# Will this change to a Trainium2 kernel pass its check?

The kernel runs 4 model parts in a row (lintf, samvit, mingru, tinystar) on the 8 cores of one Trainium2 chip. It is written with Tile and Bass and kept as a source tree under src/, which a build step joins into one file. The check builds it, runs it in the instruction-level simulator with the race detector on, and compares the outputs with a reference. The source before the change passes.

## The change

~~~diff
--- a/src/common/env.py
+++ b/src/common/env.py
@@ -12,6 +12,7 @@
     stream: Any = None
     shared: Any = None
     vectors_used: int = 0
+    split: Any = None
     y0: Any = None
     y1: Any = None
     y2: Any = None
--- a/src/common/exchange.py
+++ b/src/common/exchange.py
@@ -23,6 +23,13 @@
         inc = self.cc.remote_dma_broadcast_einops(dst, src, remote_sem=sem, repeat=pattern)
         self.cc.wait_inc(sem, inc, acquire=[dst])
         return self.cc.last_trigger
+    def gather_from(self, senders, dst_of, src, dst):
+        sem, last = self.slots.pop(0), None
+        for arm in self.env.tc.SwitchCoreId([POOL], n=ARMS):
+            me = rank_of(arm)
+            for r in range(CORES) if me in senders else ():
+                self.cc.remote_dma(dst_of(me), src, remote_sem=sem, **route(arm, (me + r) % CORES))
+            self.cc.wait_inc(sem, sum(engines_to(arm, me, r) for r in senders), acquire=[dst])
     def scatter_all(self, dst, src, pattern):
         sem = self.slots.pop(0)
         inc = self.cc.remote_dma_broadcast_einops(dst, src, remote_sem=sem, rearrange=pattern)
--- a/src/common/mm.py
+++ b/src/common/mm.py
@@ -1,3 +1,4 @@
+from src.common.types import ALU
 def contract(env, out, steps, opened=False, last=True):
     done = []
     for i, (lhs, rhs) in enumerate(steps):
@@ -9,6 +10,15 @@
     env.nc.tensor.matmul(
         out, lhsT=env.const.ident[0:n, 0:n], rhs=x, start=False, stop=late, skip_group_check=late
     )
+def split_rows(env, tenant, tag, ps, first, width):
+    nc, (rows, n) = env.nc, ps.shape
+    key = tenant.name + tag
+    if first == 0:
+        env.split[key] = [tenant.tile(f"{tag}_{part}", [rows, width]) for part in ("hi", "lo")]
+    hi, lo = (tile[:, first : first + n] for tile in env.split[key])
+    nc.scalar.copy(out=hi, in_=ps)
+    nc.vector.tensor_tensor(out=lo, in0=ps, in1=hi, op=ALU.subtract)
+    return env.split[key]
 def columns_of(env, ps, weight, moving, first=0, halves=1):
     blocks, kt = ps.shape[1], weight.shape[1]
     for i in range(blocks):
--- a/src/lintf/mlp.py
+++ b/src/lintf/mlp.py
@@ -1,34 +1,36 @@
-from src.common.mm import columns_of, contract
+from src.common.mm import add_rows, columns_of, contract, split_rows
 from src.common.norms import layer_norm
 from src.common.turn import normed_columns
-from src.common.types import ACT, ALU, F32, P
+from src.common.types import ACT, P
 from src.lintf import config as c
 def open_banks(env, plan):
     plan.ps_up = [env.arena.bank(bank, [P, c.CHUNK, c.ROWS]) for bank in c.BANKS["up"]]
     plan.ps_y = env.arena.bank(c.BANKS["y"], [c.ROWS, c.D])
-    plan.vec.open_rows(plan.ps_y[:], "b_mdown")
     for j, ps in enumerate(plan.ps_up):
         plan.vec.open_columns(ps[:], "b_mup", j * c.CHUNK)
+    plan.vec.open_rows(plan.ps_y[:], "b_mdown")
 def normed(env, plan):
     xn = layer_norm(env, plan.t, "m", [(0, plan.ps_o[:])], c.EPS, c.D)
-    plan.x1 = plan.t.tile("x1", [c.ROWS, c.D], F32)
-    open_banks(env, plan)
     plan.hm = plan.t.tile("hm", [P, c.KT, c.ROWS])
     normed_columns(
         env, c.BANKS["turn_m"], xn, lambda k: plan.hm[:, k, :], plan.vec, "g_m", "b_m", c.KT, runs=True
     )
-    env.nc.scalar.copy(out=plan.x1[:], in_=plan.ps_o[:])
+    open_banks(env, plan)
+    plan.x1 = split_rows(env, plan.t, "x1", plan.ps_o[:], 0, c.D)
 def mlp(env, plan):
     nc = env.nc
     hid = plan.t.tile("hid", [P, c.HT, c.ROWS])
     def down(j):
         steps = [(hid[:, j * c.CHUNK + i, :], plan.down[j][:, i, :]) for i in range(c.CHUNK)]
         contract(env, plan.ps_y[:], steps, opened=True, last=j == len(plan.down) - 1)
+    for part in plan.x1:
+        add_rows(env, plan.ps_y[:], part[:])
     for j, ps in enumerate(plan.ps_up):
         columns_of(env, ps, plan.up, lambda k: plan.hm[:, k, :], first=j * c.CHUNK)
         nc.scalar.activation(out=hid[:, j * c.CHUNK : (j + 1) * c.CHUNK, :], in_=ps[:], func=ACT.Gelu_apprx_tanh)
         if j:
             down(j - 1)
     down(len(plan.ps_up) - 1)
-    nc.vector.tensor_tensor(out=env.y0[:], in0=plan.ps_y[:], in1=plan.x1[:], op=ALU.add)
+def round_out(env, plan):
+    env.nc.scalar.copy(out=env.y0[:], in_=plan.ps_y[:])
 
--- a/src/lintf/qkv.py
+++ b/src/lintf/qkv.py
@@ -24,10 +24,10 @@
     contract(env, plan.ps_v[:], [(plan.h[:, k, :], w["w_v"][:, k, :]) for k in range(c.KT)], opened=True)
     plan.k = t.tile("k", [c.ROWS, c.D])
     plan.low, plan.exp = t.tile("low", [P, c.D]), t.tile("exp", [P, c.D])
+    env.nc.scalar.copy(out=plan.v[:, :, 0 : c.E], in_=plan.ps_v[:].rearrange("p (h e) -> p h e", e=c.E))
     for a in (0, c.D // 2):
         half = slice(a, a + c.D // 2)
         elu_plus_one(env, plan.k[:, half], plan.ps_k[:, half], plan.low[:, half], plan.exp[:, half])
-    env.nc.scalar.copy(out=plan.v[:, :, 0 : c.E], in_=plan.ps_v[:].rearrange("p (h e) -> p h e", e=c.E))
 def queries(env, plan):
     columns_of(env, plan.ps_q, plan.weights["w_q"], lambda k: plan.h[:, k, :])
     plan.q = plan.t.tile("q", [P, c.KT, c.ROWS])
--- a/src/mingru/gates.py
+++ b/src/mingru/gates.py
@@ -4,15 +4,18 @@
 from src.common.turn import normed_columns
 from src.common.types import ACT, ALU, F32, P
 from src.mingru import config as c
-def share_rows(env, plan):
-    xn = rms_norm(env, plan.t, "a", env.y1[:, 0 : c.D], c.EPS)
+def share_rows(env, plan, x):
+    xn = rms_norm(env, plan.t, "a", x, c.EPS)
     own = plan.t.tile("h_own", [P, c.KT, c.BLOCK])
     normed_columns(env, c.BANKS["turn_a"], xn, lambda k: own[:, k, :], plan.vec, "g_a", None, c.KT, runs=True)
     plan.h = env.shared["mg_h"]
-    sent = env.ex.gather_all(plan.h[:], own[:].rearrange("p k t -> p (k t)"), "R p f -> S p R f")
+    sent = env.ex.gather_from(
+        range(c.BLOCKS), lambda r: plan.h[:, r, :], own[:].rearrange("p k t -> p (k t)"), plan.h[:]
+    )
+    return sent
+def hand_rows(env, plan):
     plan.x = env.shared["mg_x"]
     env.ex.hand_rows(plan.x, env.y1[:, 0 : c.D], lambda r: r * c.BLOCK if r < c.BLOCKS else c.ROWS, c.BLOCK, c.PARTS)
-    return sent
 def gates(env, plan):
     nc, t = env.nc, plan.t
     half = t.tile("half", [P, 1], F32)
--- a/src/mingru/mlp.py
+++ b/src/mingru/mlp.py
@@ -1,5 +1,5 @@
 from src.common.act import twice_silu
-from src.common.mm import add_rows, contract
+from src.common.mm import add_rows, contract, split_rows
 from src.common.norms import rms_norm
 from src.common.turn import normed_columns
 from src.common.types import ALU, F32, P
@@ -16,8 +16,7 @@
     xn = rms_norm(env, t, "m", plan.ps_o[:], c.EPS)
     h = t.tile("hm", [P, c.KT, c.SLOT])
     normed_columns(env, c.BANKS["turn_m"], xn, lambda k: h[:, k, :], plan.vec, "g_m", None, c.KT, runs=True)
-    plan.x1 = t.tile("x1", [c.SLOT, c.D], F32)
-    nc.scalar.copy(out=plan.x1[:], in_=plan.ps_o[:])
+    plan.x1 = split_rows(env, t, "x1", plan.ps_o[:], 0, c.D)
     hid = t.tile("hid", [P, c.HT, c.SLOT])
     shape = [P, c.GROUP, c.SLOT]
     for j in range(c.HT // c.GROUP):
@@ -35,9 +34,13 @@
             out=hid[:, j * c.GROUP : (j + 1) * c.GROUP, :], in0=twice[:], scalar=0.5, in1=both[1][:],
             op0=ALU.mult, op1=ALU.mult,
         )
-    y = env.arena.bank(c.BANKS["down"], [c.SLOT, c.D])
-    contract(env, y[:], [(hid[:, m, :], plan.down[m // c.GROUP][:, m % c.GROUP, :]) for m in range(c.HT)])
-    nc.vector.tensor_tensor(out=env.y2[:], in0=y[:], in1=plan.x1[:], op=ALU.add)
+    y = plan.ps_y = env.arena.bank(c.BANKS["down"], [c.SLOT, c.D])
+    for i, part in enumerate(plan.x1):
+        ident = env.const.ident[0 : c.SLOT, 0 : c.SLOT]
+        nc.tensor.matmul(y[:], lhsT=ident, rhs=part[:], start=i == 0, stop=False)
+    contract(env, y[:], [(hid[:, m, :], plan.down[m // c.GROUP][:, m % c.GROUP, :]) for m in range(c.HT)], opened=True)
+def round_out(env, plan):
+    env.nc.scalar.copy(out=env.y2[:], in_=plan.ps_y[:])
 def send_out(env, plan):
     rows = env.shared["mg_out"]
     pieces = [
--- a/src/samvit/mlp.py
+++ b/src/samvit/mlp.py
@@ -1,7 +1,7 @@
-from src.common.mm import add_rows, columns_of, contract
+from src.common.mm import add_rows, columns_of, contract, split_rows
 from src.common.norms import layer_norm
 from src.common.turn import normed_columns
-from src.common.types import ACT, ALU, F32, P
+from src.common.types import ACT, P
 from src.samvit import config as c
 OWN, OTHER = slice(0, c.ROWS), slice(c.ROWS, 2 * c.ROWS)
 def open_pair_sums(env, plan, banks, bias):
@@ -31,9 +31,8 @@
     plan.hm = env.shared["sv_hm"]
     last = normed_columns(env, c.BANKS["turn_m"], xn, lambda k: plan.hm[:, 0, k, :], plan.vec, "g_m", "b_m", c.KT)
     env.ex.swap([(plan.hm[:, 1, :, :], plan.hm[:, 0, :, :])])
-    plan.x1 = plan.t.tile("x1", [c.ROWS, c.D], F32)
     for first, ps in parts:
-        env.nc.scalar.copy(out=plan.x1[:, first : first + ps.shape[1]], in_=ps)
+        plan.x1 = split_rows(env, plan.t, "x1", ps, first, c.D)
     return last
 def open_banks(env, plan):
     plan.ps_up = [env.arena.bank(bank, [P, c.CHUNK, P]) for bank in c.BANKS["up"]]
@@ -48,13 +47,16 @@
         nc.scalar.activation(out=hid[:, j * c.CHUNK : (j + 1) * c.CHUNK, :], in_=ps[:], func=ACT.Gelu_apprx_tanh)
     def steps(a, z):
         return [(hid[:, m, :], plan.down[m // c.CHUNK][:, m % c.CHUNK, a:z]) for m in range(c.HT)]
-    last = send_sums(env, plan, plan.ps_y, "y", steps)
-    plan.own = t.tile("own", [c.ROWS, c.D], F32)
     for ps, (a, z) in zip(plan.ps_y, c.WIDE):
-        nc.vector.tensor_tensor(out=plan.own[:, a:z], in0=ps[OWN, :], in1=plan.x1[:, a:z], op=ALU.add)
-    return last
+        for part in plan.x1:
+            add_rows(env, ps[OWN, :], part[:, a:z])
+    return send_sums(env, plan, plan.ps_y, "y", steps)
 def finish(env, plan):
-    env.nc.vector.tensor_tensor(out=env.y1[:], in0=plan.own[:], in1=plan.got[:], op=ALU.add)
+    for ps, (a, z) in zip(plan.ps_y, c.WIDE):
+        add_rows(env, ps[OWN, :], plan.got[:, a:z], late=True)
+def round_out(env, plan):
+    for ps, (a, z) in zip(plan.ps_y, c.WIDE):
+        env.nc.vector.tensor_copy(out=env.y1[:, a:z], in_=ps[OWN, :])
 def send_out(env, plan):
     rows = env.shared["sv_out"]
     env.ex.to_root("sv", [(lambda r: rows[r * c.ROWS : (r + 1) * c.ROWS, :], env.y1[:])])
--- a/src/samvit/qkv.py
+++ b/src/samvit/qkv.py
@@ -12,8 +12,8 @@
     vec.open_columns(plan.ps_k[:], "b_k")
     vec.open_columns(plan.ps_q[:], "b_q")
     vec.open_rows(plan.ps_v[:], "b_v")
-def normed(env, plan):
-    xn = layer_norm(env, plan.t, "a", [(0, env.y0[0 : c.ROWS, :])], c.EPS, c.SRC, c.STATS, c.REPEAT)
+def normed(env, plan, x):
+    xn = layer_norm(env, plan.t, "a", [(0, x)], c.EPS, c.SRC, c.STATS, c.REPEAT)
     plan.h = env.shared["sv_ha"]
     last = normed_columns(
         env, c.BANKS["turn_a"], xn, lambda k: plan.h[:, 0, k, :], plan.vec, "g_a", "b_a", 4, again=((4, 0), (5, 1))
--- a/src/schedule.py
+++ b/src/schedule.py
@@ -55,6 +55,7 @@
     env.y2 = h.keep("y2", [mg.SLOT, mg.D])
 def run(env):
     hand_over(env)
+    env.split = {}
     with by_hand(env), env.tc.collective(replica_groups=GROUP, shared_outs=env.shared.remote(), sems=SLOTS) as cc:
         env.ex = Exchange(env, cc)
         env.stream = Stream(env, 8)
@@ -67,97 +68,106 @@
     a.load_x(env)
     stream.run(a.first.loads)
     a.vec.clear()
-    up = a.up_loads(env)
-    stream.run(a.attention_loads(env) + up[:1])
+    stream.run(a.attention_loads(env))
     env.const = Consts(env, ts.ROWS)
     a.clear(env)
     load_table(env, ACT.Exp)
     for p in (b, d):
         p.vec.clear()
-    warm(env, 6, 10)
+    warm(env, 6, 8)
     a.first.widen()
+    lf_qkv.normed(env, a)
     lf_qkv.open_banks(env, a)
-    lf_qkv.normed(env, a)
     lf_qkv.keys_values(env, a)
     lf_state.part(env, a)
     sent = lf_state.share(env, a)
-    stream.run(up[1:] + a.down_loads(env), after=sent)
+    stream.run(a.up_loads(env) + a.down_loads(env), after=sent)
     b.load_bias(env)
     stream.run(b.vec.loads + b.attention_loads(env))
     env.const.later(env)
     lf_qkv.queries(env, a)
     lf_mix.open_bank(env, a)
+    warm(env, 6, 12)
     lf_state.total(env, a)
     lf_mix.mix(env, a)
     lf_mix.project(env, a)
     load_table(env, ACT.Gelu_apprx_tanh)
     a.vec.widen()
+    warm(env, 6, 8)
     lf_mlp.normed(env, a)
     lf_mlp.mlp(env, a)
-    b.vec.turn(sv.BANKS["vec"])
 def samvit(env, a, b, d):
     stream, g = env.stream, Mingru(env)
     g.vec.clear()
-    sv_qkv.open_banks(env, b)
-    last = sv_qkv.normed(env, b)
-    stream.run(b.up_loads(env), after=last)
+    b.vec.turn(sv.BANKS["vec"])
+    last = sv_qkv.normed(env, b, a.ps_y[0 : sv.ROWS, :])
+    lf_mlp.round_out(env, a)
+    stream.run(b.up_loads(env) + (down := b.down_loads(env))[:4], after=last)
     load_table(env, ACT.Exp)
     lf_out.send_out(env, a)
+    sv_qkv.open_banks(env, b)
     sv_attn.open_scores(env, b)
+    warm(env, 3, 6)
     sv_qkv.heads(env, b)
     sv_attn.scores(env, b)
     sv_attn.weights(env, b)
     sv_mlp.open_projection(env, b)
     sv_attn.mix(env, b)
     last = sv_mlp.project(env, b)
-    down = b.down_loads(env)
-    stream.run(down[:3], after=last)
+    stream.run(down[4:], after=last)
     load_table(env, ACT.Gelu_apprx_tanh)
     last = sv_mlp.share_normed(env, b)
-    stream.run(down[3:] + g.loads(env), after=last)
+    stream.run(g.loads(env) + d.cache_loads(env, "k_past"), after=last)
     sv_mlp.open_banks(env, b)
+    warm(env, 3, 8)
     last = sv_mlp.mlp(env, b)
-    stream.run(d.vec.loads + d.cache_loads(env, "k_past"), after=last)
+    mlp = g.mlp_loads(env)
+    stream.run(d.vec.loads + mlp[:1], after=last)
     sv_mlp.finish(env, b)
-    mingru(env, b, g, d)
-def mingru(env, b, g, d):
+    mingru(env, b, g, d, mlp)
+def mingru(env, b, g, d, mlp):
     stream = env.stream
     g.vec.turn(mg.BANKS["vec"])
     g.vec.widen()
-    sent = mg_gates.share_rows(env, g)
-    mlp = g.mlp_loads(env)
-    stream.run(mlp[:1], after=sent)
+    last = mg_gates.share_rows(env, g, b.ps_y[0][0 : mg.BLOCK, :])
+    sv_mlp.round_out(env, b)
+    stream.run(mlp[1:3], after=last)
+    mg_gates.hand_rows(env, g)
     sv_mlp.send_out(env, b)
+    warm(env, 2, 10)
     mg_gates.gates(env, g)
     sent = mg_gates.recur(env, g)
     d.place_weights(env)
-    stream.run(mlp[1:], after=sent)
-    stream.run(d.loads(env, ("w_k", "w_v", "w_q")) + d.cache_loads(env, "v_past") + d.loads(env, ("w_o", "w_up", "w_down")))
+    stream.run(mlp[3:], after=sent)
+    stream.run(d.loads(env, ("w_q", "w_k", "w_v")) + d.cache_loads(env, "v_past") + d.loads(env, ("w_o", "w_up", "w_down")))
     d.vec.turn(ts.BANKS["vec"])
     d.vec.widen()
     ts_cache.turn_keys(env, d, range(ts.DUOS))
     mg_mlp.open_projection(env, g)
     mg_mlp.project(env, g)
+    warm(env, 0, 8)
     mg_mlp.mlp(env, g)
     tinystar(env, g, d)
 def tinystar(env, g, d):
-    ts_qkv.open_banks(env, d)
-    ts_qkv.normed(env, d)
+    ts_qkv.normed(env, d, g.ps_y[0 : ts.ROWS, :])
+    mg_mlp.round_out(env, g)
     load_table(env, ACT.Exp)
     mg_mlp.send_out(env, g)
+    ts_qkv.open_banks(env, d)
+    ts_qkv.queries(env, d)
     ts_qkv.new_entries(env, d)
-    ts_qkv.queries(env, d)
     ts_cache.order_values(env, d)
     ts_attn.scores(env, d)
     ts_attn.weights(env, d)
+    ts_mlp.open_projection(env, d)
     ts_attn.mix(env, d)
-    ts_mlp.open_projection(env, d)
     ts_mlp.project(env, d)
     load_table(env, ACT.Gelu_apprx_tanh)
     ts_mlp.share_normed(env, d)
     ts_mlp.open_banks(env, d)
     for store in (lf_out.store, sv_mlp.store, mg_mlp.store):
         store(env)
+    warm(env, 0, 8)
     ts_mlp.mlp(env, d)
     ts_mlp.finish(env, d)
     ts_mlp.send_out(env, d)
--- a/src/tinystar/attn.py
+++ b/src/tinystar/attn.py
@@ -14,12 +14,15 @@
 def weights(env, plan):
     nc, t = env.nc, plan.t
     plan.pt = t.tile("pt", [P, c.CHUNKS, c.DUOS * c.LANES])
-    for i, (ps, (first, n)) in enumerate(zip(plan.s, SETS)):
+    parts = []
+    for i, (ps, (_, n)) in enumerate(zip(plan.s, SETS)):
         rows = n * c.LANES
         low = t.tile(f"low{i}", [rows, 1], F32)
         nc.vector.tensor_reduce(out=low[:], in_=ps[:], axis=FREE, op=ALU.max, negate=True)
         p, total = t.tile(f"p{i}", [rows, c.KEYS]), t.tile(f"total{i}", [rows, 1], F32)
         nc.scalar.activation(out=p[:], in_=ps[:], func=ACT.Exp, bias=low[:], accum_out=total[:])
+        parts.append((p, total, rows))
+    for i, ((p, total, rows), (first, n)) in enumerate(zip(parts, SETS)):
         nc.vector.reciprocal(out=total[:], in_=total[:])
         nc.vector.tensor_scalar(out=p[:], in0=p[:], scalar1=total[:], scalar2=None, op0=ALU.mult)
         turned = env.arena.bank(c.BANKS["pt"][i], [P, c.CHUNKS, rows], BF16)
--- a/src/tinystar/qkv.py
+++ b/src/tinystar/qkv.py
@@ -9,8 +9,7 @@
     plan.ps_q = [env.arena.bank(bank, [c.ROWS, z - a]) for bank, (a, z) in zip(c.BANKS["q"], c.WIDE)]
     for ps, (a, _) in zip(plan.ps_q, c.WIDE):
         vec.open_rows(ps[:], "b_q", a)
-def normed(env, plan):
-    x = env.y2[0 : c.ROWS, :]
+def normed(env, plan, x):
     parts = [(0, x), (c.SRC, x[:, 0 : c.D - c.SRC])]
     xn = layer_norm(env, plan.t, "a", parts, c.EPS, c.D, c.STATS, c.REPEAT)
     plan.h = plan.t.tile("h", [P, c.KT, c.ROWS])
~~~

## Review

The diff moves bank openings and the reads of a.ps_y, b.ps_y and g.ps_y past later bank uses. Which banks does the mingru config name, and where are its arena.bank calls made?

~~~text
$ grep -rnE 'BANKS|arena\.bank|^    "?[a-z_]+"?: |SLOTS|ARMS|WIDE =|ROWS =|BLOCK =|BLOCKS =|D = ' src/mingru
src/mingru/gates.py:10:    normed_columns(env, c.BANKS["turn_a"], xn, lambda k: own[:, k, :], plan.vec, "g_a", None, c.KT, runs=True)
src/mingru/gates.py:24:        ps[name] = env.arena.bank(c.BANKS[name], [P, c.ROWS])
src/mingru/config.py:3:ROWS, BLOCK, BLOCKS = 320, 64, 5
src/mingru/config.py:16:BANKS = dict(vec=3, turn_a=(3, 0), f=4, u=5, y=6, o=7, turn_m=(2, 3), gate=(4, 0), up=(5, 1), down=6)
src/mingru/mlp.py:8:    plan.ps_o = env.arena.bank(c.BANKS["o"], [c.SLOT, c.D])
src/mingru/mlp.py:18:    normed_columns(env, c.BANKS["turn_m"], xn, lambda k: h[:, k, :], plan.vec, "g_m", None, c.KT, runs=True)
src/mingru/mlp.py:26:            ps = env.arena.bank(c.BANKS[name][j], shape)
src/mingru/mlp.py:38:    y = env.arena.bank(c.BANKS["down"], [c.SLOT, c.D])
~~~

The mingru banks are printed in src/mingru/config.py:16: vec 3, turn_a 3 and 0, gates 4 to 6, o 7, down 6. The diff passes b.ps_y[0] into mingru and a.ps_y into samvit, so their banks matter. Which banks do the other configs give, and which sizes decide the tiles?

~~~text
$ grep -rnE 'BANKS|^ +[a-z_]+=|arena\.bank|^[A-Z_, ]+ = |def bank' src
src/tinystar/config.py:2:PREFIX = "tinystar_"
src/tinystar/config.py:3:ROWS, TOTAL = 12, 96
src/tinystar/config.py:4:SRC, D, KT = 512, 768, 6
src/tinystar/config.py:5:HEADS, E = 12, 64
src/tinystar/config.py:6:DUOS = ROWS // 2
src/tinystar/config.py:7:PAST, MAIN, CHUNKS, REST = 704, 5, 6, 64
src/tinystar/config.py:8:KEYS = PAST + 1
src/tinystar/config.py:9:LANES = 32
src/tinystar/config.py:10:SCALE = 0.125
src/tinystar/config.py:11:HID, HT = 384, 3
src/tinystar/config.py:12:EPS = 1e-5
src/tinystar/config.py:13:STATS, REPEAT = ((0, 0, 256), (0, 256, 512)), 0
src/tinystar/config.py:14:WIDE = ((0, 512), (512, 768))
src/tinystar/config.py:15:SHARDS = {
src/tinystar/config.py:19:VECTORS = dict(
src/tinystar/config.py:20:    rows=("b_k", "b_v", "b_q", "b_o", "b_up", "b_down"), runs=(("g_a", 1), ("b_a", 1), ("g_m", 1), ("b_m", 1)), twice=("b_k",)
src/tinystar/config.py:22:BANKS = dict(
src/tinystar/config.py:23:    vec=3, cache=(3, 7), turn_a=(2, 7), q=(3, 4), new=5, turn_q=6, s=(0, 2), pt=(4, 5), mix=7, o=(0, 1), turn_m=(2, 7),
src/tinystar/config.py:24:    up=3, part=(4, 5), y=(6, 0),
src/tinystar/mlp.py:7:    plan.ps_o = [env.arena.bank(bank, [c.ROWS, z - a]) for bank, (a, z) in zip(c.BANKS["o"], c.WIDE)]
src/tinystar/mlp.py:16:    plan.ps_up = env.arena.bank(c.BANKS["up"], [P, c.HT, c.TOTAL])
src/tinystar/mlp.py:22:    normed_columns(env, c.BANKS["turn_m"], xn, lambda k: own[:, k, :], plan.vec, "g_m", "b_m", c.KT, runs=True)
src/tinystar/mlp.py:39:        ps = env.arena.bank(c.BANKS["part"][i], [c.TOTAL, z - a])
src/tinystar/mlp.py:46:    plan.ps_y = [env.arena.bank(bank, [c.ROWS, z - a]) for bank, (a, z) in zip(c.BANKS["y"], c.WIDE)]
src/tinystar/attn.py:4:SETS = ((0, 4), (4, 2))
src/tinystar/attn.py:7:    for (first, n), bank in zip(SETS, c.BANKS["s"]):
src/tinystar/attn.py:8:        ps = env.arena.bank(bank, [n * c.LANES, c.KEYS])
src/tinystar/attn.py:25:        turned = env.arena.bank(c.BANKS["pt"][i], [P, c.CHUNKS, rows], BF16)
src/tinystar/attn.py:36:    ps = env.arena.bank(c.BANKS["mix"], [P, c.DUOS, c.LANES])
src/tinystar/cache.py:6:        ps = env.arena.bank(c.BANKS["cache"][duo % 2], [P, c.PAST], BF16)
src/tinystar/qkv.py:8:    plan.ps_new = env.arena.bank(c.BANKS["new"], [P, 2 * P])
src/tinystar/qkv.py:9:    plan.ps_q = [env.arena.bank(bank, [c.ROWS, z - a]) for bank, (a, z) in zip(c.BANKS["q"], c.WIDE)]
src/tinystar/qkv.py:18:        env, c.BANKS["turn_a"], xn, lambda k: plan.h[:, k, :], plan.vec, "g_a", "b_a", c.KT, runs=True
src/tinystar/qkv.py:42:    ps = env.arena.bank(c.BANKS["turn_q"], [P, c.HEADS, c.ROWS], BF16)
src/samvit/config.py:2:PREFIX = "samvit_"
src/samvit/config.py:3:POSITIONS, ROWS, WINDOW = 512, 64, 128
src/samvit/config.py:4:SRC, D, KT = 512, 768, 6
src/samvit/config.py:5:HEADS, E = 6, 64
src/samvit/config.py:6:PAIRS = HEADS // 2
src/samvit/config.py:7:HALF = HEADS // 2
(167 lines in all)
~~~

The tinystar banks are printed (turn_a 2 and 7, q 3 and 4, new 5, y 6 and 0), but the list stopped before the rest of src/samvit/config.py. The diff's env.arena.bank decides slots. Which banks do samvit and lintf give, and where is bank defined?

~~~text
$ grep -rnE 'BANKS = |^    [a-z_]+=.*[0-9],?$|def bank|class Arena|WIDE = |^ROWS|^POSITIONS|^SLOT|^HID|STATS|^RANKS|^    up=|^\)|^    [a-z]+=\(' src
src/tinystar/config.py:3:ROWS, TOTAL = 12, 96
src/tinystar/config.py:11:HID, HT = 384, 3
src/tinystar/config.py:13:STATS, REPEAT = ((0, 0, 256), (0, 256, 512)), 0
src/tinystar/config.py:14:WIDE = ((0, 512), (512, 768))
src/tinystar/config.py:20:    rows=("b_k", "b_v", "b_q", "b_o", "b_up", "b_down"), runs=(("g_a", 1), ("b_a", 1), ("g_m", 1), ("b_m", 1)), twice=("b_k",)
src/tinystar/config.py:21:)
src/tinystar/config.py:22:BANKS = dict(
src/tinystar/config.py:24:    up=3, part=(4, 5), y=(6, 0),
src/tinystar/config.py:25:)
src/tinystar/qkv.py:15:    xn = layer_norm(env, plan.t, "a", parts, c.EPS, c.D, c.STATS, c.REPEAT)
src/samvit/config.py:3:POSITIONS, ROWS, WINDOW = 512, 64, 128
src/samvit/config.py:9:HID, HT, CHUNK, CHUNKS = 1536, 12, 4, 3
src/samvit/config.py:12:STATS, REPEAT = ((0, 0, 256), (0, 256, 512)), 0
src/samvit/config.py:13:WIDE = ((0, 512), (512, 768))
src/samvit/config.py:20:BANKS = dict(
src/samvit/config.py:22:)
src/samvit/qkv.py:16:    xn = layer_norm(env, plan.t, "a", [(0, env.y0[0 : c.ROWS, :])], c.EPS, c.SRC, c.STATS, c.REPEAT)
src/schedule.py:30:SLOTS = 15
src/common/arena.py:4:BANKS = 8
src/common/arena.py:15:)
src/common/arena.py:39:class Arena:
src/common/arena.py:45:    def bank(self, first, shape, dtype=F32):
src/common/types.py:13:)
src/common/norms.py:2:STATS = 6
src/common/norms.py:11:    st, mv = tenant.tile(f"{tag}_st", [rows, n, STATS], F32), tenant.tile(f"{tag}_mv", [rows, 2], F32)
src/mingru/config.py:3:ROWS, BLOCK, BLOCKS = 320, 64, 5
src/mingru/config.py:9:HID, HT, GROUP = 1536, 12, 6
src/mingru/config.py:16:BANKS = dict(vec=3, turn_a=(3, 0), f=4, u=5, y=6, o=7, turn_m=(2, 3), gate=(4, 0), up=(5, 1), down=6)
src/lintf/config.py:2:POSITIONS, HALF, PART = 1024, 512, 64
src/lintf/config.py:3:ROWS = 128
src/lintf/config.py:7:HID, HT, CHUNK = 2048, 16, 4
src/lintf/config.py:13:BANKS = dict(
src/lintf/config.py:15:    up=(2, 3, 4, 5), y=6,
src/lintf/config.py:16:)
~~~

The definition of the class behind env.arena has likely its own file, beside src/common/mm.py of the diff. How does src/common/exchange.py order the new gather_from?

~~~text
$ cat -n src/common/exchange.py | sed -n '1,75p'
1	from concourse.libnrt import PhysicalAddress, get_dma_mask_from_physical, logical_to_physical_core_id
2	from src.common.types import CORES, POOL, SP
3	GROUP = [list(range(CORES))]
4	ARMS = 256
5	def rank_of(arm):
6	    return arm.logical % CORES
7	def route(arm, rank):
8	    phys = logical_to_physical_core_id(arm.logical - rank_of(arm) + rank, arm.node_id_4, trn_type="TRN2")
9	    pa = PhysicalAddress.from_phys(phys)
10	    return dict(pid=pa.pnc, routing_id=pa.rid, dma_engine_mask=get_dma_mask_from_physical(arm.pa.phys, phys))
11	def engines_to(arm, rank, sender):
12	    base = arm.logical - rank_of(arm)
13	    a, b = (logical_to_physical_core_id(base + r, arm.node_id_4, trn_type="TRN2") for r in (sender, rank))
14	    return bin(get_dma_mask_from_physical(a, b)).count("1")
15	class Exchange:
16	    def __init__(self, env, cc):
17	        self.env, self.cc, self.slots, self.pending = env, cc, list(cc.sems), {}
18	    def arms(self, engines):
19	        for arm in self.env.tc.SwitchCoreId(engines, n=ARMS):
20	            yield rank_of(arm)
21	    def gather_all(self, dst, src, pattern):
22	        sem = self.slots.pop(0)
23	        inc = self.cc.remote_dma_broadcast_einops(dst, src, remote_sem=sem, repeat=pattern)
24	        self.cc.wait_inc(sem, inc, acquire=[dst])
25	        return self.cc.last_trigger
26	    def scatter_all(self, dst, src, pattern):
27	        sem = self.slots.pop(0)
28	        inc = self.cc.remote_dma_broadcast_einops(dst, src, remote_sem=sem, rearrange=pattern)
29	        self.cc.wait_inc(sem, inc, acquire=[dst])
30	        return self.cc.last_trigger
31	    def swap(self, pairs):
32	        sem = self.slots.pop(0)
33	        for arm in self.env.tc.SwitchCoreId([POOL], n=ARMS):
34	            to = route(arm, rank_of(arm) ^ 1)
35	            for dst, src in pairs:
36	                self.cc.remote_dma(dst, src, remote_sem=sem, **to)
37	        self.cc.wait_inc(sem, 16 * len(pairs), acquire=[dst for dst, _ in pairs])
38	    def to_root(self, key, pieces):
39	        sem = self.slots.pop(0)
40	        for arm in self.env.tc.SwitchCoreId([POOL], n=ARMS):
41	            for dst_of, src in pieces:
42	                self.cc.remote_dma(dst_of(rank_of(arm)), src, remote_sem=sem, **route(arm, 0))
43	        self.pending[key] = (sem, len(pieces))
44	    def at_root(self, key, rows, out):
45	        sem, n = self.pending.pop(key)
46	        for arm in self.env.tc.SwitchCoreId([POOL, SP], n=ARMS):
47	            if rank_of(arm) == 0:
48	                self.cc.wait_inc(sem, n * sum(engines_to(arm, 0, r) for r in range(CORES)), acquire=[rows])
49	                self.env.nc.sync.dma_start(out=out, in_=rows)
50	    def hand_rows(self, dst, src, first_of, rows, parts):
51	        sem = self.slots.pop(0)
52	        def pieces(sender, owner):
53	            for first, n, at in parts:
54	                lo = max(first + n * owner, first_of(sender))
55	                hi = min(first + n * (owner + 1), first_of(sender) + rows)
56	                if lo < hi:
57	                    yield lo - first_of(sender), at + lo - first - n * owner, hi - lo
58	        for arm in self.env.tc.SwitchCoreId([POOL], n=ARMS):
59	            me = rank_of(arm)
60	            for owner in range(CORES):
61	                for a, b, n in pieces(me, owner):
62	                    self.cc.remote_dma(
63	                        dst[b : b + n, :], src[a : a + n, :], remote_sem=sem, **route(arm, owner)
64	                    )
65	            got = sum(engines_to(arm, me, r) for r in range(CORES) for _ in pieces(r, me))
66	            self.cc.wait_inc(sem, got, acquire=[dst[:]])
~~~

gather_from has the form of hand_rows (exchange.py:58-66): Pool switch, sends, then wait_inc, on a slot popped once. The grep named src/common/arena.py:39 and 45. How is a bank placed, and what frees it?

~~~text
$ cat -n src/common/arena.py | sed -n '1,75p'
1	from src.common.types import BF16, F32, P, size_of
2	KB = 1024
3	BANK = 2 * KB
4	BANKS = 8
5	ALIGN = 32
6	LIMIT = 207 * KB
7	SIZES = (
8	    ("const", 3 * KB),
9	    ("vectors", 3 * KB),
10	    ("work", 24 * KB),
11	    ("shared", 30 * KB),
12	    ("cache", 26912),
13	    ("weights_a", 48 * KB),
14	    ("weights_b", 72 * KB),
15	)
16	def _zones():
17	    zones, at = {}, 0
18	    for name, size in SIZES:
19	        zones[name] = (at, size)
20	        at += size
21	    assert at <= LIMIT, at
22	    return zones
23	ZONES = _zones()
24	def bytes_of(shape, dtype):
25	    n = size_of(dtype)
26	    for extent in shape[1:]:
27	        n *= extent
28	    return n
29	class Tenant:
30	    def __init__(self, arena, zone, name):
31	        self.arena, self.zone, self.name = arena, zone, name
32	        self.start, self.size = ZONES[zone]
33	        self.used = 0
34	    def tile(self, name, shape, dtype=BF16):
35	        at = self.used
36	        self.used += -(-bytes_of(shape, dtype) // ALIGN) * ALIGN
37	        assert self.used <= self.size, f"{self.zone}: {self.name}.{name} ends at {self.used} of {self.size}"
38	        return self.arena.sbuf.tile(list(shape), dtype, name=f"{self.name}_{name}", offset=self.start + at)
39	class Arena:
40	    def __init__(self, sbuf, psum):
41	        self.sbuf, self.psum = sbuf, psum
42	        self._serial = 0
43	    def tenant(self, zone, name):
44	        return Tenant(self, zone, name)
45	    def bank(self, first, shape, dtype=F32):
46	        assert shape[0] <= P and first * BANK + bytes_of(shape, dtype) <= BANKS * BANK, (first, shape)
47	        self._serial += 1
48	        return self.psum.tile(list(shape), dtype, name=f"bank{first}_{self._serial}", offset=first * BANK)
~~~

The config grep named src/samvit/config.py:20 and its BANKS without the contents. The diff reads b.ps_y late, in mingru. Which bank holds samvit's y and which banks do its earlier steps use?

~~~text
$ cat -n src/samvit/config.py | sed -n '1,24p'
1	from src.common.types import PAIR
2	PREFIX = "samvit_"
3	POSITIONS, ROWS, WINDOW = 512, 64, 128
4	SRC, D, KT = 512, 768, 6
5	HEADS, E = 6, 64
6	PAIRS = HEADS // 2
7	HALF = HEADS // 2
8	SCALE = 0.125
9	HID, HT, CHUNK, CHUNKS = 1536, 12, 4, 3
10	EPS = 1e-6
11	BIAS_MID, BIAS_LEN = 511, 1023
12	STATS, REPEAT = ((0, 0, 256), (0, 256, 512)), 0
13	WIDE = ((0, 512), (512, 768))
14	SHARDS = {
15	    **{PREFIX + name: (None, PAIR) for name in ("w_k", "w_v", "w_q", "w_up")},
16	    **{PREFIX + name: (PAIR,) for name in ("b_k", "b_v", "b_q", "b_up")},
17	    **{PREFIX + name: (PAIR, None) for name in ("pos_bias", "w_o", "w_down")},
18	}
19	VECTORS = dict(rows=("g_a", "b_a", "b_k", "b_v", "b_q", "b_o", "g_m", "b_m", "b_up", "b_down"))
20	BANKS = dict(
21	    vec=0, turn_a=(0, 7), k=1, v=2, q=4, s=(5, 6), pt=(7, 0), mix=1, o=(2, 3), turn_m=(7, 0), up=(4, 5, 6), y=(1, 0),
22	)
~~~

The diff hands rows of a.ps_y and of b.ps_y to normed_columns through the norms, and share_rows uses turn_a banks 3 and 0 before the round out. What does src/common/turn.py do with a bank pair when runs is set?

~~~text
$ cat -n src/common/turn.py | sed -n '1,50p'
1	from src.common.types import ACT, ALU, BF16, P
2	def turn_blocks(env, bank, src, blocks):
3	    nc, rows = env.nc, src.shape[0]
4	    ps = env.arena.bank(bank, [P, blocks, rows], BF16)
5	    for k in range(blocks):
6	        nc.tensor.transpose(ps[:, k, :], src[:, k * P : (k + 1) * P], env.const.ident[0:rows, 0:rows])
7	    return ps
8	def scaled_out(env, out, ps, gain, bias=None, on_act=False):
9	    nc = env.nc
10	    if on_act:
11	        return nc.scalar.activation(
12	            out=out, in_=ps, func=ACT.Identity, scale=gain, bias=0.0 if bias is None else bias
13	        )
14	    if bias is None:
15	        return nc.vector.tensor_scalar(out=out, in0=ps, scalar1=gain, scalar2=None, op0=ALU.mult)
16	    return nc.vector.tensor_scalar(out=out, in0=ps, scalar1=gain, scalar2=bias, op0=ALU.mult, op1=ALU.add)
17	def normed_columns(env, banks, xn, out_of, vec, gain, bias, blocks, again=(), runs=False):
18	    nc, rows, last = env.nc, xn.shape[0], None
19	    n = -(-blocks // 2)
20	    ps = [env.arena.bank(b, [P, n, rows], BF16) for b in banks]
21	    for k in range(blocks):
22	        cols = slice(k, blocks * P, blocks) if runs else slice(k * P, (k + 1) * P)
23	        nc.tensor.transpose(ps[k % 2][:, k // 2, :], xn[:, cols], env.const.ident[0:rows, 0:rows])
24	    for k, j in [(k, k) for k in range(blocks)] + list(again):
25	        b = None if bias is None else vec.col(bias, k)
26	        last = scaled_out(env, out_of(k), ps[j % 2][:, j // 2, :], vec.col(gain, k), b, on_act=j % 2 == 1)
27	    return last
~~~

samvit ps_y[1] is bank 0 (config.py:21), mingru turn_a takes bank 0 (config.py:16, turn.py:20), and round_out reads ps_y[1] later: hazard one. Others: the None after gather_from, mg_h, the split tiles. How are the pools, by_hand, streams and shared tiles set up?

~~~text
$ grep -rnE 'by_hand|tile_pool|psum|release|after|last_trigger|"mg_h"|mg_h|add_dep|depend|manual|alloc|def keep' src
src/main.py:10:        psum = stack.enter_context(tc.psum_pool(name="banks", bufs=1))
src/main.py:11:        env = Env(nc=tc.nc, tc=tc, ins=ins, outs=outs, arena=Arena(sbuf, psum))
src/schedule.py:5:from src.common.order import by_hand, load_table
src/schedule.py:40:    h.receive("mg_h", [P, 8, mg.KT * mg.BLOCK])
src/schedule.py:58:    with by_hand(env), env.tc.collective(replica_groups=GROUP, shared_outs=env.shared.remote(), sems=SLOTS) as cc:
src/schedule.py:84:    stream.run(up[1:] + a.down_loads(env), after=sent)
src/schedule.py:103:    stream.run(b.up_loads(env), after=last)
src/schedule.py:114:    stream.run(down[:3], after=last)
src/schedule.py:117:    stream.run(down[3:] + g.loads(env), after=last)
src/schedule.py:120:    stream.run(d.vec.loads + d.cache_loads(env, "k_past"), after=last)
src/schedule.py:129:    stream.run(mlp[:1], after=sent)
src/schedule.py:134:    stream.run(mlp[1:], after=sent)
src/common/handover.py:11:    def keep(self, name, shape, clear=False):
src/common/arena.py:40:    def __init__(self, sbuf, psum):
src/common/arena.py:41:        self.sbuf, self.psum = sbuf, psum
src/common/arena.py:48:        return self.psum.tile(list(shape), dtype, name=f"bank{first}_{self._serial}", offset=first * BANK)
src/common/stream.py:8:        self.ring = [env.tc.alloc_semaphore(f"stream{i}") for i in range(ring)]
src/common/stream.py:9:    def run(self, loads, after=None):
src/common/stream.py:12:        vectors = tc.alloc_semaphore(f"vectors{self.sections}")
src/common/stream.py:30:        if after is not None:
src/common/stream.py:31:            follow(self.env, section, after)
src/common/order.py:4:def by_hand(env):
src/common/order.py:5:    return env.tc.manual_schedule(engines={PE, DVE, ACTE, POOL, SP})
src/common/order.py:10:    env.tc.add_manual_dep(later, earlier.ins.name, WAIT, reason="order by hand")
src/common/exchange.py:25:        return self.cc.last_trigger
src/common/exchange.py:30:        return self.cc.last_trigger
src/mingru/gates.py:11:    plan.h = env.shared["mg_h"]
~~~

arena.py:45-48 places each bank through psum.tile with an offset and has no release call. The new tile on bank 0 either frees the old one or waits for its readers. How does Tile treat a read of a tile whose offset was allocated again?

~~~text
$ grep -rnE 'offset.*(overlap|tile|alloc|releas)|overlap|released tile|use.?after|[Dd]eadlock' docs
(library or docs, not printed)
~~~

None as after skips the follow in stream.py:30, so the loads only lose an order. mg_h is [P, 8, KT * BLOCK] (schedule.py:40), which fits the slice r. The grep named 02-tile.md:48-62 and 206. Does a first write on reused bytes wait for later readers of the old tile, or is the read then stale?

~~~text
$ cat -n docs/trainium-docs/programming-models/02-tile.md | sed -n '44,66p'
(library or docs, not printed)
~~~

The bank rule is one side; the other side is the samvit output. The diff changes src/samvit/mlp.py, whose ps_y is made by open_pair_sums from banks 1 and 0. Which rows and columns does each tile have, and what does send_sums do with them?

~~~text
$ cat -n src/samvit/mlp.py | sed -n '1,62p'
1	from src.common.mm import add_rows, columns_of, contract
2	from src.common.norms import layer_norm
3	from src.common.turn import normed_columns
4	from src.common.types import ACT, ALU, F32, P
5	from src.samvit import config as c
6	OWN, OTHER = slice(0, c.ROWS), slice(c.ROWS, 2 * c.ROWS)
7	def open_pair_sums(env, plan, banks, bias):
8	    out = [env.arena.bank(bank, [P, z - a]) for bank, (a, z) in zip(banks, c.WIDE)]
9	    for ps, (a, _) in zip(out, c.WIDE):
10	        plan.vec.open_rows(ps[:], bias, a, half=True)
11	    return out
12	def send_sums(env, plan, sums, name, steps_of):
13	    sent, plan.got = plan.t.tile("sent_" + name, [P, c.D]), env.shared["sv_" + name]
14	    for i, (ps, (a, z)) in enumerate(zip(sums, c.WIDE)):
15	        contract(env, ps[:], steps_of(a, z), opened=True)
16	        last = (env.nc.vector.tensor_copy if i else env.nc.scalar.copy)(out=sent[OTHER, a:z], in_=ps[OTHER, :])
17	    env.ex.swap([(plan.got[:], sent[OTHER, :])])
18	    return last
19	def open_projection(env, plan):
20	    plan.ps_o = open_pair_sums(env, plan, c.BANKS["o"], "b_o")
21	    for ps, (a, z) in zip(plan.ps_o, c.WIDE):
22	        add_rows(env, ps[OWN, :], env.y0[OWN, a % c.SRC : a % c.SRC + z - a])
23	def project(env, plan):
24	    w = plan.weights["w_o"]
25	    return send_sums(env, plan, plan.ps_o, "o", lambda a, z: [(plan.mixed[:, k, :], w[:, k, a:z]) for k in range(c.PAIRS)])
26	def share_normed(env, plan):
27	    for ps, (a, z) in zip(plan.ps_o, c.WIDE):
28	        add_rows(env, ps[OWN, :], plan.got[:, a:z], late=True)
29	    parts = [(a, ps[OWN, :]) for ps, (a, _) in zip(plan.ps_o, c.WIDE)]
30	    xn = layer_norm(env, plan.t, "m", parts, c.EPS, c.D)
31	    plan.hm = env.shared["sv_hm"]
32	    last = normed_columns(env, c.BANKS["turn_m"], xn, lambda k: plan.hm[:, 0, k, :], plan.vec, "g_m", "b_m", c.KT)
33	    env.ex.swap([(plan.hm[:, 1, :, :], plan.hm[:, 0, :, :])])
34	    plan.x1 = plan.t.tile("x1", [c.ROWS, c.D], F32)
35	    for first, ps in parts:
36	        env.nc.scalar.copy(out=plan.x1[:, first : first + ps.shape[1]], in_=ps)
37	    return last
38	def open_banks(env, plan):
39	    plan.ps_up = [env.arena.bank(bank, [P, c.CHUNK, P]) for bank in c.BANKS["up"]]
40	    for j, ps in enumerate(plan.ps_up):
41	        plan.vec.open_columns(ps[:], "b_up", j * c.CHUNK)
42	    plan.ps_y = open_pair_sums(env, plan, c.BANKS["y"], "b_down")
43	def mlp(env, plan):
44	    nc, t = env.nc, plan.t
45	    hid = t.tile("hid", [P, c.HT, P])
46	    for j, ps in enumerate(plan.ps_up):
47	        columns_of(env, ps, plan.up, lambda k: plan.hm[:, :, k, :], first=j * c.CHUNK, halves=2)
48	        nc.scalar.activation(out=hid[:, j * c.CHUNK : (j + 1) * c.CHUNK, :], in_=ps[:], func=ACT.Gelu_apprx_tanh)
49	    def steps(a, z):
50	        return [(hid[:, m, :], plan.down[m // c.CHUNK][:, m % c.CHUNK, a:z]) for m in range(c.HT)]
51	    last = send_sums(env, plan, plan.ps_y, "y", steps)
52	    plan.own = t.tile("own", [c.ROWS, c.D], F32)
53	    for ps, (a, z) in zip(plan.ps_y, c.WIDE):
54	        nc.vector.tensor_tensor(out=plan.own[:, a:z], in0=ps[OWN, :], in1=plan.x1[:, a:z], op=ALU.add)
55	    return last
56	def finish(env, plan):
57	    env.nc.vector.tensor_tensor(out=env.y1[:], in0=plan.own[:], in1=plan.got[:], op=ALU.add)
58	def send_out(env, plan):
59	    rows = env.shared["sv_out"]
60	    env.ex.to_root("sv", [(lambda r: rows[r * c.ROWS : (r + 1) * c.ROWS, :], env.y1[:])])
61	def store(env):
62	    env.ex.at_root("sv", env.shared["sv_out"][:, :], env.outs[1][:, :])
~~~

02-tile.md:48: for tiles placed with offset=, a first write is held back until the last use of each tile written before on those bytes. 02-tile.md:206: in a manual schedule, the build ends in a deadlock if an instruction wants a pool slot that nothing but a later instruction of its own engine frees. samvit/mlp.py:8 puts ps_y[1], columns 512 to 768, on bank 0. Do D and KT of mingru make the transposes use bank 0 and leave Vector work ahead of round_out?

~~~text
$ cat -n src/mingru/config.py | sed -n '1,18p'
1	from src.common.types import ALL
2	PREFIX = "mingru_"
3	ROWS, BLOCK, BLOCKS = 320, 64, 5
4	D, KT = 512, 4
5	CHANNELS = 1024
6	NEXT, REST, FIRST_NEXT = 12, 28, 224
7	REST_AT, SLOT = 32, 60
8	PARTS = ((FIRST_NEXT, NEXT, 0), (0, REST, REST_AT))
9	HID, HT, GROUP = 1536, 12, 6
10	EPS, SHIFT = 1e-6, 1.5
11	SHARDS = {
12	    PREFIX + "w_y": (None, ALL), PREFIX + "w_u": (None, ALL), PREFIX + "w_f": (None, ALL),
13	    PREFIX + "b_u": (ALL,), PREFIX + "b_f": (ALL,),
14	}
15	VECTORS = dict(rows=("b_u", "b_f", "b_o"), runs=(("g_a", 1), ("g_m", 1)))
16	BANKS = dict(vec=3, turn_a=(3, 0), f=4, u=5, y=6, o=7, turn_m=(2, 3), gate=(4, 0), up=(5, 1), down=6)
~~~

D is 512 and KT is 4 (mingru/config.py:4), so transposes k=1 and k=3 write bank 0, and the Vector output of k=2 comes before round_out. With ps_y[1] still to be read there, that is a cycle. Does the check report the deadlock?

## Verdict

1. The change reads samvit's output sums in PSUM and writes env.y1 from them in the new round_out, after share_rows. Before, samvit/mlp.py:54 read ps_y into plan.own ahead of mingru.
2. ps_y is on banks 1 and 0 (samvit/config.py:21). ps_y[1] holds columns 512 to 768 (samvit/mlp.py:8, config.py:13) from offset 0 of bank 0. mingru's turn_a is (3, 0) (mingru/config.py:16), also from offset 0 (arena.py:48).
3. For tiles placed with offset=, as in arena.py:48, Tile holds a first write back until the last use of each tile written before on those bytes. For ps_y[1] that is now the tensor_copy of round_out.
4. KT is 4. On PE, transpose k=1 writes bank 0 (turn.py:21-23) and stands ahead of k=2. On Vector, scaled_out of k=2 (turn.py:24-26) needs transpose k=2 and stands ahead of round_out. by_hand keeps the written order of PE and DVE (order.py:5). So k=1 waits for round_out, round_out for k=2's output, and that for k=1: a cycle.
5. gather_from pops one slot and waits as hand_rows does (exchange.py:50-66). It returns None, so stream.py:30 drops one order. mg_h fits (schedule.py:40).
6. lintf's y on bank 6 (lintf/config.py:15) misses samvit's turn_a (0, 7), and mingru's down on 6 misses tinystar's (2, 7).
7. Still open: SBUF zone space for the split tiles, the ring order of the moved loads, and the engine counts of gather_from. The cycle of step 4 weighs most: deadlock.

Forecast: deadlock.

## The check

~~~text
tile_stack_lintf_samvit_mingru_tinystar.py: 38 modules, 1464 lines
E   concourse.bass_interp.DeadlockException: Deadlock detected!
E   Tile bank0_48_3573 (needed by I-3575, InstMatmult from src/common/turn.py:23) is waiting for a slot of tag 'offset=0 bytes=2048 bufs=1 align_bytes=32' of pool 'banks' (bufs=1); all of that tag's slots are held by bank0_44_3160.
E   If the tiles on a line above must be live at the same time, raise bufs= for their tag or give some of them another tag.
E   If tiles on the same bytes must be live at the same time, give one of them other bytes, for example with offset= or a larger ring window.
Core 0 deadlocked waiting for tile slot bank0_48_3573 (space=PSUM, bytes=262144, tag=Some("offset=0 bytes=2048 bufs=1 align_bytes=32_banks_98")) in I-3575
(cores stuck: [0]; every core's waits and its program are in check.log)
1 failed
~~~

## Finding the cause

The message names one wait of the cycle: bank0_48, likely mingru's second turn_a tile, waits for bank0_44. Before moving turn_a, its new bank must be free at that point. Where does warm place its tile, and what else names banks through the samvit to mingru stretch?

~~~text
$ grep -rnE 'def warm|warm\(|\.bank\(|turn_m|BANKS\["vec"\]' src
src/tinystar/config.py:23:    vec=3, cache=(3, 7), turn_a=(2, 7), q=(3, 4), new=5, turn_q=6, s=(0, 2), pt=(4, 5), mix=7, o=(0, 1), turn_m=(2, 7),
src/tinystar/mlp.py:7:    plan.ps_o = [env.arena.bank(bank, [c.ROWS, z - a]) for bank, (a, z) in zip(c.BANKS["o"], c.WIDE)]
src/tinystar/mlp.py:16:    plan.ps_up = env.arena.bank(c.BANKS["up"], [P, c.HT, c.TOTAL])
src/tinystar/mlp.py:22:    normed_columns(env, c.BANKS["turn_m"], xn, lambda k: own[:, k, :], plan.vec, "g_m", "b_m", c.KT, runs=True)
src/tinystar/mlp.py:39:        ps = env.arena.bank(c.BANKS["part"][i], [c.TOTAL, z - a])
src/tinystar/mlp.py:46:    plan.ps_y = [env.arena.bank(bank, [c.ROWS, z - a]) for bank, (a, z) in zip(c.BANKS["y"], c.WIDE)]
src/tinystar/attn.py:8:        ps = env.arena.bank(bank, [n * c.LANES, c.KEYS])
src/tinystar/attn.py:28:        turned = env.arena.bank(c.BANKS["pt"][i], [P, c.CHUNKS, rows], BF16)
src/tinystar/attn.py:39:    ps = env.arena.bank(c.BANKS["mix"], [P, c.DUOS, c.LANES])
src/tinystar/cache.py:6:        ps = env.arena.bank(c.BANKS["cache"][duo % 2], [P, c.PAST], BF16)
src/tinystar/qkv.py:8:    plan.ps_new = env.arena.bank(c.BANKS["new"], [P, 2 * P])
src/tinystar/qkv.py:9:    plan.ps_q = [env.arena.bank(bank, [c.ROWS, z - a]) for bank, (a, z) in zip(c.BANKS["q"], c.WIDE)]
src/tinystar/qkv.py:41:    ps = env.arena.bank(c.BANKS["turn_q"], [P, c.HEADS, c.ROWS], BF16)
src/samvit/config.py:21:    vec=0, turn_a=(0, 7), k=1, v=2, q=4, s=(5, 6), pt=(7, 0), mix=1, o=(2, 3), turn_m=(7, 0), up=(4, 5, 6), y=(1, 0),
src/samvit/mlp.py:8:    out = [env.arena.bank(bank, [P, z - a]) for bank, (a, z) in zip(banks, c.WIDE)]
src/samvit/mlp.py:32:    last = normed_columns(env, c.BANKS["turn_m"], xn, lambda k: plan.hm[:, 0, k, :], plan.vec, "g_m", "b_m", c.KT)
src/samvit/mlp.py:38:    plan.ps_up = [env.arena.bank(bank, [P, c.CHUNK, P]) for bank in c.BANKS["up"]]
src/samvit/attn.py:8:        ps = env.arena.bank(bank, [c.WINDOW, c.HALF, c.WINDOW])
src/samvit/attn.py:28:        turned = env.arena.bank(bank, [P, c.HALF, P], BF16)
src/samvit/attn.py:37:    ps = env.arena.bank(c.BANKS["mix"], [P, c.PAIRS, c.WINDOW])
src/samvit/qkv.py:10:    plan.ps_k, plan.ps_q = (env.arena.bank(b[n], [P, c.PAIRS, c.WINDOW]) for n in ("k", "q"))
src/samvit/qkv.py:11:    plan.ps_v = env.arena.bank(b["v"], [c.WINDOW, c.HEADS * c.E])
src/schedule.py:77:    warm(env, 6, 8)
src/schedule.py:90:    warm(env, 6, 12)
src/schedule.py:96:    warm(env, 6, 8)
src/schedule.py:102:    b.vec.turn(sv.BANKS["vec"])
src/schedule.py:110:    warm(env, 3, 6)
src/schedule.py:122:    warm(env, 3, 8)
src/schedule.py:130:    g.vec.turn(mg.BANKS["vec"])
src/schedule.py:137:    warm(env, 2, 10)
src/schedule.py:143:    d.vec.turn(ts.BANKS["vec"])
src/schedule.py:148:    warm(env, 0, 8)
src/schedule.py:170:    warm(env, 0, 8)
src/common/mm.py:29:def warm(env, bank, n, width=512):
src/common/mm.py:30:    ps = env.arena.bank(bank, [128, width])
src/common/turn.py:4:    ps = env.arena.bank(bank, [P, blocks, rows], BF16)
src/common/turn.py:20:    ps = [env.arena.bank(b, [P, n, rows], BF16) for b in banks]
src/common/vectors.py:34:        ps = self.env.arena.bank(bank, [P, self.n_rows])
src/mingru/gates.py:27:        ps[name] = env.arena.bank(c.BANKS[name], [P, c.ROWS])
src/mingru/config.py:16:BANKS = dict(vec=3, turn_a=(3, 0), f=4, u=5, y=6, o=7, turn_m=(2, 3), gate=(4, 0), up=(5, 1), down=6)
(57 lines in all)
~~~

The message says the slots are held by bank0_44. The stretch of src/schedule.py from samvit into mingru decides which banks are alive there. In what order do share_rows, round_out, hand_rows and warm stand?

~~~text
$ cat -n src/schedule.py | sed -n '98,157p'
98	    lf_mlp.mlp(env, a)
99	def samvit(env, a, b, d):
100	    stream, g = env.stream, Mingru(env)
101	    g.vec.clear()
102	    b.vec.turn(sv.BANKS["vec"])
103	    last = sv_qkv.normed(env, b, a.ps_y[0 : sv.ROWS, :])
104	    lf_mlp.round_out(env, a)
105	    stream.run(b.up_loads(env) + (down := b.down_loads(env))[:4], after=last)
106	    load_table(env, ACT.Exp)
107	    lf_out.send_out(env, a)
108	    sv_qkv.open_banks(env, b)
109	    sv_attn.open_scores(env, b)
110	    warm(env, 3, 6)
111	    sv_qkv.heads(env, b)
112	    sv_attn.scores(env, b)
113	    sv_attn.weights(env, b)
114	    sv_mlp.open_projection(env, b)
115	    sv_attn.mix(env, b)
116	    last = sv_mlp.project(env, b)
117	    stream.run(down[4:], after=last)
118	    load_table(env, ACT.Gelu_apprx_tanh)
119	    last = sv_mlp.share_normed(env, b)
120	    stream.run(g.loads(env) + d.cache_loads(env, "k_past"), after=last)
121	    sv_mlp.open_banks(env, b)
122	    warm(env, 3, 8)
123	    last = sv_mlp.mlp(env, b)
124	    mlp = g.mlp_loads(env)
125	    stream.run(d.vec.loads + mlp[:1], after=last)
126	    sv_mlp.finish(env, b)
127	    mingru(env, b, g, d, mlp)
128	def mingru(env, b, g, d, mlp):
129	    stream = env.stream
130	    g.vec.turn(mg.BANKS["vec"])
131	    g.vec.widen()
132	    last = mg_gates.share_rows(env, g, b.ps_y[0][0 : mg.BLOCK, :])
133	    sv_mlp.round_out(env, b)
134	    stream.run(mlp[1:3], after=last)
135	    mg_gates.hand_rows(env, g)
136	    sv_mlp.send_out(env, b)
137	    warm(env, 2, 10)
138	    mg_gates.gates(env, g)
139	    sent = mg_gates.recur(env, g)
140	    d.place_weights(env)
141	    stream.run(mlp[3:], after=sent)
142	    stream.run(d.loads(env, ("w_q", "w_k", "w_v")) + d.cache_loads(env, "v_past") + d.loads(env, ("w_o", "w_up", "w_down")))
143	    d.vec.turn(ts.BANKS["vec"])
144	    d.vec.widen()
145	    ts_cache.turn_keys(env, d, range(ts.DUOS))
146	    mg_mlp.open_projection(env, g)
147	    mg_mlp.project(env, g)
148	    warm(env, 0, 8)
149	    mg_mlp.mlp(env, g)
150	    tinystar(env, g, d)
151	def tinystar(env, g, d):
152	    ts_qkv.normed(env, d, g.ps_y[0 : ts.ROWS, :])
153	    mg_mlp.round_out(env, g)
154	    load_table(env, ACT.Exp)
155	    mg_mlp.send_out(env, g)
156	    ts_qkv.open_banks(env, d)
157	    ts_qkv.queries(env, d)
~~~

warm opens its own bank tile (mm.py:30) and takes bank 2 after share_rows (schedule.py:137). Bank 7 last held samvit's turn_m (samvit/config.py:21), read out in share_normed at schedule.py:119, and mingru's o opens at 146. Does the kernel pass with turn_a on 3 and 7?

The scheduler names bank0_48, the tile of the transpose at turn.py:23, waiting for bank0_44, which is likely samvit's ps_y[1] on bank 0 (samvit/config.py:21). The change makes round_out read ps_y[1] at schedule.py:133, after share_rows at 132 opens turn_a on banks 3 and 0. The first bank 0 transpose waits for that read. On Vector, round_out stands after the scaled output of block 2, whose transpose stands on PE after the waiting transpose of block 1. The circle cannot open. Before the change, mlp read ps_y into plan.own ahead of share_rows. Moving the second turn_a tile to bank 7 should free it: samvit's turn_m on bank 7 is read at schedule.py:119, and mingru's o opens there at 146.

~~~diff
--- a/src/mingru/config.py
+++ b/src/mingru/config.py
@@ -13,5 +13,5 @@
     PREFIX + "b_u": (ALL,), PREFIX + "b_f": (ALL,),
 }
 VECTORS = dict(rows=("b_u", "b_f", "b_o"), runs=(("g_a", 1), ("g_m", 1)))
-BANKS = dict(vec=3, turn_a=(3, 0), f=4, u=5, y=6, o=7, turn_m=(2, 3), gate=(4, 0), up=(5, 1), down=6)
+BANKS = dict(vec=3, turn_a=(3, 7), f=4, u=5, y=6, o=7, turn_m=(2, 3), gate=(4, 0), up=(5, 1), down=6)
 
~~~

The scheduler's deadlock on bank 0 should go away, since no tile is opened over ps_y before round_out has read it. The kernel likely builds and passes; still open are the engine counts of gather_from.

~~~text
tile_stack_lintf_samvit_mingru_tinystar.py: 38 modules, 1464 lines
Relative error of output 0 in the simulator: 2.725e-03
Relative error of output 1 in the simulator: 3.810e-03
Relative error of output 2 in the simulator: 4.899e-03
Relative error of output 3 in the simulator: 5.425e-03
1 passed
~~~

## Why

The changed kernel stopped at the build, in Tile's scheduler: bank0_48, needed by a matmult at src/common/turn.py:23, waited for a slot held by bank0_44, likely samvit's ps_y[1], which lies on bank 0 (src/samvit/config.py:21). The change lets round_out read ps_y[1] at src/schedule.py:133, after share_rows at line 132 has opened mingru's turn_a on banks 3 and 0. On Vector, round_out stands behind the scaled output of block 2, whose transpose stands on PE behind block 1's waiting one. With only turn_a changed to banks 3 and 7, the check passed, which bears out the clash on bank 0.

In these runs, reading ps_y[1] behind share_rows failed while turn_a shared its bank; reading it ahead of share_rows, or behind it with turn_a on another bank, held.

Read before the verdict: src/common/exchange.py:1-75, src/common/arena.py:1-75, src/samvit/config.py:1-24, src/common/turn.py:1-50, docs/trainium-docs/programming-models/02-tile.md:44-66, src/samvit/mlp.py:1-62, src/mingru/config.py:1-18.
